# Will this change to a Trainium2 kernel pass its check?

The kernel runs 3 model parts in a row (bitnet, griffin, tinyllama) on the 8 cores of one Trainium2 chip. It is written with Tile and Bass and kept as a source tree under src/, which a build step joins into one file. The check builds it, runs it in the instruction-level simulator with the race detector on, and compares the outputs with a reference. The source before the change passes.

## The change

~~~diff
--- a/src/bitnet/down.py
+++ b/src/bitnet/down.py
@@ -35,7 +35,7 @@
     nc, tokens, bank, (landing, z) = f.nc, slice(128 * h, 128 * (h + 1)), f.banks[(0, 3)[h]], ((b.sum0, g.z0), (b.sum1, g.z1))[h]
     with section(f, f"bitnet_sum{h}") as s:
         if h:
-            spin(f, s, 4, 2)
+            spin(f, s, 2, 2)
         ready = add(f, landing, bank)
         s.finish(f.pe, ready, landing, f.consts.ident)
         nc.vector.wait_ge(f.pe.sem, ready)
--- a/src/griffin/plan.py
+++ b/src/griffin/plan.py
@@ -32,7 +32,7 @@
         f"feed{_h}": ("wide", 16384 + 1024 * _h, [128, 2, 128], F32),
         f"trail{_h}": ("wide", 18432 + 1024 * _h, [128, 2, 128], F32),
         **landing(f"xG{_h}", "pair", 4096 * _h, [128, 4, 2, 128]),
-        **landing(f"uG{_h}", "pair", 8192 + 4096 * _h, [128, 4, 2, 128]),
+        **landing(f"uG{_h}", "side", 4096 * _h, [128, 4, 2, 128]),
         **landing(f"mG{_h}", "wide", 4096 * _h, [128, 4, 2, 128]),
         **landing(f"zG{_h}", "pair", 4096 * _h, [128, 4, 2, 128]),
     })
--- a/src/schedule.py
+++ b/src/schedule.py
@@ -80,7 +80,7 @@
     f.stream.load("behind_z", griffin_loads.branches(f, gw) + griffin_hidden[:2], behind=b.zG2[:1])
     warm.wait(f, "z", 8)
     rows = (g.statsx0, g.row0), (g.statsx1, g.row1)
-    with gather(f, spreads=[g.xG0, g.xG1, *[(t, t) for t, _ in rows]], shares=[b.sum0, b.sum1], hops=3) as wire:
+    with gather(f, spreads=[g.xG0, g.xG1, *[(t, t) for t, _ in rows], g.uG0, g.uG1], shares=[b.sum0, b.sum1], hops=4) as wire:
         gate_up.run(f, b, w)
         down.parts(f, b, w)
         shares(wire, (b.sum0, down.sources(b, 0)), (b.sum1, down.sources(b, 1)))
@@ -94,7 +94,10 @@
         branches.near(f, g, gw)
         down.squares(f, b, g, 1)
         halves(wire, [g.xG1], [g.z1], "s0 s1 h0", rows[1])
+        branches.run(f, g, gw)
+        halves(wire, (g.uG0, g.uG1), (g.u0, g.u1), "s0 h0 s1 h1")
     f.stream.load("keys_values", tiny_loads.keys_values(f, tw), engine=f.nc.gpsimd)
+    warm.wait(f, "u", 2, bank=2)
 def shared_head(m):
     half = lambda x, r: x[..., TOKENS_HALF * (r % 2) : TOKENS_HALF * (r % 2 + 1)]
     return Piece(m.mixG2, m.mix2[:], place=lambda t, r, far: half(t[:, r % 4 // 2], r), part=half)
@@ -109,10 +112,6 @@
     order = [(die, i) for i in range(len(sums)) for die in (0, 1)]
     wire.hops([Share(*one) for one in sums], order)
 def griffin(f, b, bw, g, w, e, t, tw):
-    with gather(f, spreads=[g.uG0, g.uG1]) as wire:
-        branches.run(f, g, w)
-        halves(wire, (g.uG0, g.uG1), (g.u0, g.u1), "s0 h0 s1 h1")
-        warm.wait(f, "u", 3, bank=2)
     with gather(f, spreads=[g.mG0, g.mG1, g.zG0, g.zG1, (g.statsz, g.statsz)], hops=2) as wire:
         gates.run(f, g, w)
         halves(wire, (g.mG0, g.mG1), (g.m0, g.m1), "s0 h0 s1 h1")
~~~

## Review

The diff moves the uG gather from its own gather block in griffin into the earlier block of src/schedule.py, and moves uG0 and uG1 from the region pair to side. The first question is what src/schedule.py orders around these hunks: which blocks, halves, loads and waits stand before and after the moved lines.

~~~text
$ cat -n src/schedule.py | sed -n '50,129p'
50	    down.clear_repeats(f, w)
51	    f.ids.read(f.nc.gpsimd)
52	    f.ids.read(f.nc.vector)
53	    f.stream.load("bitnet_heads", bitnet_loads.heads(f, w))
54	    vectors.turn(f, True)
55	    lift.run(f, m, w)
56	    f.stream.fine = True
57	    heads = [Piece(m.mixG0, m.mix0[:]), Piece(m.mixG1, m.mix1[:]), shared_head(m)]
58	    with gather(f, spreads=[m.mixG0, m.mixG1, m.mixG2, b.zG0, b.zG1, b.zG2, (b.stats, b.stats)], hops=4, spares=[m.spare[:]], local=[m.kvG]) as wire:
59	        large, small = bitnet_loads.out_weights(f, w), bitnet_loads.own_columns(f, m) + vectors.rest_loads(f, 2)
60	        attend.first(f, m, w, [small[0], large[0], *small[1:3], large[1], small[3]])
61	        f.stream.load("bitnet_gate", hidden, share=HALF)
62	        f.stream.load("bitnet_lower", lower, share=THIN)
63	        spare = (f.consts.zero[:16, :8], m.spare)
64	        wire.hops([Piece((m.kvG, m.kvG), m.kv[:], place=lambda t, r, far: t[:], senders=SOURCES, spare=spare, local=True)], [(1, 0)])
65	        attend.step(f, m, w)
66	        wire.hops(heads[:1], [(1, 0), (2, 0)])
67	        attend.last_two(f, m)
68	        wire.hops(heads[1:], [(1, 0), (1, 1), (2, 0), (2, 1)])
69	        f.ids.read(f.nc.tensor)
70	        mix_out.early(f, m, w, 0)
71	        lift.turn_own(f, m)
72	        vectors.turn(f, False)
73	        prepare.taps(f, g)
74	        prepare.run(f, g)
75	        warm.wait(f, "mix1", 3)
76	        mix_out.early(f, m, w, 1)
77	        warm.wait(f, "mix2", 2)
78	        mix_out.last(f, m, b, w)
79	        exchange(wire, (b.zG0, b.zG1, b.zG2), (b.z0, b.z1, b.z2), squares=(b.stats, b.row))
80	    f.stream.load("behind_z", griffin_loads.branches(f, gw) + griffin_hidden[:2], behind=b.zG2[:1])
81	    warm.wait(f, "z", 8)
82	    rows = (g.statsx0, g.row0), (g.statsx1, g.row1)
83	    with gather(f, spreads=[g.xG0, g.xG1, *[(t, t) for t, _ in rows]], shares=[b.sum0, b.sum1], hops=3) as wire:
84	        gate_up.run(f, b, w)
85	        down.parts(f, b, w)
86	        shares(wire, (b.sum0, down.sources(b, 0)), (b.sum1, down.sources(b, 1)))
87	        late = griffin_loads.gate_r(f, gw) + griffin_loads.gate_i(f, gw) + griffin_loads.out(f, gw) + griffin_hidden[2:]
88	        f.stream.load("griffin_weights", late + griffin_loads.down(f, gw), behind=[b.sum1], share=THIN)
89	        down.total(f, b, g, 0)
90	        down.squares(f, b, g, 0)
91	        halves(wire, [g.xG0], [g.z0], "s0 s1 h0", rows[0])
92	        down.total(f, b, g, 1)
93	        down.keep_rest(f, b)
94	        branches.near(f, g, gw)
95	        down.squares(f, b, g, 1)
96	        halves(wire, [g.xG1], [g.z1], "s0 s1 h0", rows[1])
97	    f.stream.load("keys_values", tiny_loads.keys_values(f, tw), engine=f.nc.gpsimd)
98	def shared_head(m):
99	    half = lambda x, r: x[..., TOKENS_HALF * (r % 2) : TOKENS_HALF * (r % 2 + 1)]
100	    return Piece(m.mixG2, m.mix2[:], place=lambda t, r, far: half(t[:, r % 4 // 2], r), part=half)
101	def exchange(wire, landings, sources, squares, small=False, **more):
102	    pieces = [Piece(landing, source[:], small=small) for landing, source in zip(landings, sources)]
103	    order = [(1, i) for i in range(len(pieces) + 1)] + [(2, i) for i in range(len(pieces)) if not small]
104	    wire.hops(pieces + [row(*squares)], order, **more)
105	def halves(wire, landings, sources, order, *rows):
106	    pieces = [Piece(landing, source[:]) for landing, source in zip(landings, sources)] + [row(*one) for one in rows]
107	    wire.hops(pieces, [("sh".index(step[0]) + 1, int(step[1])) for step in order.split()])
108	def shares(wire, *sums):
109	    order = [(die, i) for i in range(len(sums)) for die in (0, 1)]
110	    wire.hops([Share(*one) for one in sums], order)
111	def griffin(f, b, bw, g, w, e, t, tw):
112	    with gather(f, spreads=[g.uG0, g.uG1]) as wire:
113	        branches.run(f, g, w)
114	        halves(wire, (g.uG0, g.uG1), (g.u0, g.u1), "s0 h0 s1 h1")
115	        warm.wait(f, "u", 3, bank=2)
116	    with gather(f, spreads=[g.mG0, g.mG1, g.zG0, g.zG1, (g.statsz, g.statsz)], hops=2) as wire:
117	        gates.run(f, g, w)
118	        halves(wire, (g.mG0, g.mG1), (g.m0, g.m1), "s0 h0 s1 h1")
119	        f.ids.read(f.nc.scalar)
120	        down.rest_parts(f, b, bw, range(4), (5, 6, 1, 2))
121	        griffin_mix_out.run(f, g, w, b.y, 0)
122	        down.rest_parts(f, b, bw, range(4, 7), (7, 4, 5))
123	        griffin_mix_out.squares(f, g, 0)
124	        griffin_mix_out.run(f, g, w, b.y, 1)
125	        down.rest_parts(f, b, bw, range(7, 8), (6,))
126	        griffin_mix_out.squares(f, g, 1)
127	        halves(wire, (g.zG0, g.zG1), (g.zz0, g.zz1), "s0 h0 s1 s2 h1", (g.statsz, g.row))
128	    keys, values = tiny_loads.past(f, e)
129	    f.stream.load("caches", [keys] + tiny_loads.queries(f, tw) + [values], share=THIN)
~~~

The diff also changes one line of the placement table in src/griffin/plan.py. The question is which other tiles of that table lie in pair, side and wide, at which offsets, and what the table says about their sizes.

~~~text
$ cat -n src/griffin/plan.py | sed -n '1,75p'
1	from src.common.arena import F32, landing
2	PLAN = {
3	    "diag": ("fix", 3200, [128, 2, 4, 128]),
4	    "soft": ("fix", 5248, [128, 2], F32),
5	    "half_r": ("fix", 5280, [128, 2], F32),
6	    "half_i": ("fix", 5312, [128, 2], F32),
7	    "bsum": ("fix", 5344, [128, 2], F32),
8	    "tmp": ("fix", 5376, [128, 2], F32),
9	    "statsx0": ("fix", 1280, [8, 128], F32),
10	    "statsx1": ("fix", 1792, [8, 128], F32),
11	    "statsz": ("last", 16384, [8, 256], F32),
12	    "row": ("last", 18432, [1, 256], F32),
13	    "row0": ("last", 18432, [1, 128], F32),
14	    "row1": ("last", 18944, [1, 128], F32),
15	}
16	for _h in (0, 1):
17	    PLAN.update({
18	        f"m{_h}": ("work", 512 * _h, [128, 2, 128]),
19	        f"zz{_h}": ("work", 1024 + 512 * _h, [128, 2, 128]),
20	        f"sq{_h}": ("work", 3840 + 512 * _h, [128, 2, 128]),
21	        f"z{_h}": ("work", 4864 + 512 * _h, [128, 2, 128]),
22	        f"yy{_h}": ("work", 4864 + 512 * _h, [128, 2, 128]),
23	        f"rbc{_h}": ("work", 5888 + 512 * _h, [128, 128], F32),
24	        f"p{_h}": ("deep", 15360 + 544 * _h, [128, 2, 131]),
25	        f"u{_h}": ("deep", 16448 + 512 * _h, [128, 2, 128]),
26	        f"side{_h}": ("deep", 17472 + 512 * _h, [128, 2, 128]),
27	        f"x1{_h}": ("work", 11840 + 1024 * _h, [128, 2, 128], F32),
28	        f"branch{_h}": ("deep", 18496 + 1024 * _h, [128, 2, 128], F32),
29	        f"keep{_h}": ("deep", 18496 + 1024 * _h, [128, 2, 128], F32),
30	        f"rest{_h}": ("deep", 20544 + 1024 * _h, [128, 2, 128], F32),
31	        f"open{_h}": ("deep", 22592 + 1024 * _h, [128, 2, 128], F32),
32	        f"feed{_h}": ("wide", 16384 + 1024 * _h, [128, 2, 128], F32),
33	        f"trail{_h}": ("wide", 18432 + 1024 * _h, [128, 2, 128], F32),
34	        **landing(f"xG{_h}", "pair", 4096 * _h, [128, 4, 2, 128]),
35	        **landing(f"uG{_h}", "pair", 8192 + 4096 * _h, [128, 4, 2, 128]),
36	        **landing(f"mG{_h}", "wide", 4096 * _h, [128, 4, 2, 128]),
37	        **landing(f"zG{_h}", "pair", 4096 * _h, [128, 4, 2, 128]),
38	    })
39	    PLAN[f"sum{_h}"] = ("wide", 4096 * _h, [128, 8, 256])
40	    for _j in range(4):
41	        PLAN[f"part{_h}{_j}"] = ("pair", 4096 + 8192 * _h + 1024 * _j, [128, 2, 256])
42	    for _i, _n in enumerate(("t", "gel", "v")):
43	        PLAN[f"{_n}{_h}"] = ("tail", 15360 + 1024 * (3 * _h + _i), [128, 2, 128], F32)
44	    for _j in (0, 1):
45	        PLAN[f"hid{_h}{_j}"] = ("work", (3072, 0, 2048, 2560)[2 * _h + _j], [128, 2, 128])
46	WEIGHTS = {
47	    "wu": ("last", 0, 2, 256),
48	    "wy": ("last", 8192, 2, 256),
49	    "wr": ("stem", 19968, 2, 256),
50	    "wi": ("stem", 0, 2, 256),
51	    "wo": ("stem", 8192, 2, 256),
52	    "wmg": ("front", 0, 2, 512),
53	    "wmu": ("front", 16384, 2, 512),
54	}
55	WEIGHTS = {f"{n}{j}": (zone, at + 16 * cols * j, [128, 8, cols]) for n, (zone, at, count, cols) in WEIGHTS.items() for j in range(count)}
56	for _k in range(4):
57	    WEIGHTS[f"wmd{_k}"] = ("side", 4096 * _k, [128, 2048])
~~~

The reads showed uG0 and uG1 now at side 0 and 4096, and wmd0 to wmd3 at side 4096 times k. The line 88 load, which includes griffin_loads.down, stands before the new uG hop at line 98. The question is who else lies in side, and where wmd tiles are made and read.

~~~text
$ grep -rnE '"side"|wmd|wd\b|uG|griffin_hidden|def landing|keep_rest|rest_parts' src
src/griffin/gates.py:13:            landing = (g.uG0, g.uG1)[h]
src/griffin/down.py:13:    hids, weights = ((g.hid00, g.hid01), (g.hid10, g.hid11))[h], (w.wmd0, w.wmd1, w.wmd2, w.wmd3)
src/griffin/plan.py:35:        **landing(f"uG{_h}", "pair", 8192 + 4096 * _h, [128, 4, 2, 128]),
src/griffin/plan.py:57:    WEIGHTS[f"wmd{_k}"] = ("side", 4096 * _k, [128, 2048])
src/griffin/loads.py:20:    return [(t, [(cut(t[:, :]), cut(src[128 * k : 128 * (k + 1), :]))]) for k, t in enumerate((w.wmd0, w.wmd1, w.wmd2, w.wmd3))]
src/griffin/hand_back.py:5:def landing(f):
src/schedule.py:41:    griffin_hidden = griffin_loads.hidden(f, gw)
src/schedule.py:80:    f.stream.load("behind_z", griffin_loads.branches(f, gw) + griffin_hidden[:2], behind=b.zG2[:1])
src/schedule.py:87:        late = griffin_loads.gate_r(f, gw) + griffin_loads.gate_i(f, gw) + griffin_loads.out(f, gw) + griffin_hidden[2:]
src/schedule.py:93:        down.keep_rest(f, b)
src/schedule.py:112:    with gather(f, spreads=[g.uG0, g.uG1]) as wire:
src/schedule.py:114:        halves(wire, (g.uG0, g.uG1), (g.u0, g.u1), "s0 h0 s1 h1")
src/schedule.py:120:        down.rest_parts(f, b, bw, range(4), (5, 6, 1, 2))
src/schedule.py:122:        down.rest_parts(f, b, bw, range(4, 7), (7, 4, 5))
src/schedule.py:125:        down.rest_parts(f, b, bw, range(7, 8), (6,))
src/common/arena.py:10:    "side": 16384,
src/common/arena.py:42:def landing(name, zone, at, shape, dtype=BF16):
src/bitnet/down.py:55:def keep_rest(f, b):
src/bitnet/down.py:56:    with section(f, "bitnet_keep_rest") as s:
src/bitnet/down.py:60:def rest_parts(f, b, w, owners, banks):
src/bitnet/plan.py:73:    WEIGHTS[f"wo{_i}"] = ("side", 7680 * _i, [128, 10, 384])
src/bitnet/plan.py:76:    WEIGHTS[f"wd{_j}"] = ("tail", 5120 * _j, [128, 2560])
src/bitnet/hand_back.py:5:def landing(f):
~~~

The same reads left open what griffin_loads.down, called on line 88 of src/schedule.py, really loads. The question here is which tiles that function and its neighbours name, and in what order.

~~~text
$ cat -n src/griffin/loads.py | sed -n '1,50p'
1	from src.common.stream import near_far
2	def piece(f, t, name, j, count):
3	    return near_far(f, t, f.ins[name], lambda rows: rows.rearrange("(r j p) c -> j p r c", j=count, p=128)[j])
4	def pieces(f, tensors, name):
5	    return [piece(f, t, name, j, len(tensors)) for j, t in enumerate(tensors)]
6	def branches(f, w):
7	    u, y = pieces(f, (w.wu0, w.wu1), "griffin_w_u"), pieces(f, (w.wy0, w.wy1), "griffin_w_y")
8	    return [u[0], y[0], u[1], y[1]]
9	def gate_r(f, w):
10	    return pieces(f, (w.wr0, w.wr1), "griffin_w_r")
11	def gate_i(f, w):
12	    return pieces(f, (w.wi0, w.wi1), "griffin_w_i")
13	def out(f, w):
14	    return pieces(f, (w.wo0, w.wo1), "griffin_w_o")
15	def hidden(f, w):
16	    g, u = pieces(f, (w.wmg0, w.wmg1), "griffin_w_mgate"), pieces(f, (w.wmu0, w.wmu1), "griffin_w_mup")
17	    return [g[0], u[0], g[1], u[1]]
18	def down(f, w):
19	    src, cut = f.ins["griffin_w_mdown"], lambda x: x.rearrange("p (a c) -> p a c", c=512)
20	    return [(t, [(cut(t[:, :]), cut(src[128 * k : 128 * (k + 1), :]))]) for k, t in enumerate((w.wmd0, w.wmd1, w.wmd2, w.wmd3))]
~~~

The reads did not show how a placement such as side 0 becomes memory, nor how overlapping tiles wait. The question is where arena and stream are defined, so that the code deciding reuse can be opened next.

~~~text
$ grep -rnE '^def |^class |^    def |^from src.common.arena' src/common
src/common/sums.py:1:def leave(f, s, bank, part, ready, engine, owner=None):
src/common/sums.py:7:def add(f, landing, bank):
src/common/ids.py:1:class Ids:
src/common/ids.py:2:    def __init__(self, nc):
src/common/ids.py:4:    def read(self, *engines):
src/common/ids.py:7:    def pid(self, engine):
src/common/ids.py:12:    def half(self, engine):
src/common/ids.py:14:    def pair(self, engine):
src/common/ids.py:16:    def die(self, engine, other=False):
src/common/tokens.py:1:from src.common.arena import narrow
src/common/tokens.py:2:def turn_back(f, s, chunk, rows, bank, out):
src/common/norm.py:3:def inverse_root(f, out, total, width):
src/common/norm.py:10:def squares_row(f, s, groups, row, width, bank, used, at=0):
src/common/norm.py:25:def spread(f, out, stats, at):
src/common/warm.py:2:def spin(f, s, count, bank):
src/common/warm.py:7:def wait(f, name, count, bank=7):
src/common/arena.py:16:def _starts():
src/common/arena.py:23:class Arena:
src/common/arena.py:24:    def __init__(self, nc, stack):
src/common/arena.py:29:    def place(self, name, zone, at, shape, dtype=BF16):
src/common/arena.py:35:    def place_all(self, prefix, table):
src/common/arena.py:37:class Places:
src/common/arena.py:38:    def __init__(self, tensors):
src/common/arena.py:42:def landing(name, zone, at, shape, dtype=BF16):
src/common/arena.py:47:def narrow(bank, cols):
src/common/lines.py:2:class Line:
src/common/lines.py:3:    def __init__(self, tc, name):
src/common/lines.py:5:    def up(self, inst, by=1):
src/common/lines.py:9:class Section:
src/common/lines.py:10:    def __init__(self):
src/common/lines.py:12:    def finish(self, line, value, *tensors):
src/common/lines.py:15:def section(f, name):
src/common/frame.py:2:from src.common.arena import Arena
src/common/frame.py:6:class Frame:
src/common/frame.py:7:    def __init__(self, tc, ins, outs, stack):
src/common/frame.py:16:    def place(self, prefix, table):
src/common/stream.py:7:def near_far(f, t, src, view, cols=slice(None), out=slice(None), engine=None):
src/common/stream.py:14:class Stream:
src/common/stream.py:15:    def __init__(self, f):
src/common/stream.py:22:    def issue(self, s, loads, after=None, engine=None, share=WIDE):
(69 lines in all)
~~~

Hazard A: line 88 of src/schedule.py fills wmd0 and wmd1 at side 0 to 8191, where uG0 and uG1 now land. Other hazards: B, the wire with hops=4; C, the gates section reading uG; D, bank 2. First for A: does src/common/stream.py wait by tensor, by sum1, or by queue?

~~~text
$ cat -n src/common/stream.py | sed -n '1,60p'
1	from concourse import bass
2	from src.common.lines import Line, section
3	RING = 8
4	WIDE = 16384
5	HALF = 8192
6	THIN = 4096
7	def near_far(f, t, src, view, cols=slice(None), out=slice(None), engine=None):
8	    half, parts = src.shape[0] // 2, []
9	    for other in (False, True):
10	        rows = src[bass.ds(f.ids.die(engine or f.nc.sync, other) * half, half), cols]
11	        n = t.shape[1] // 2
12	        parts.append((t[:, n * other : n * (other + 1), out], view(rows)))
13	    return (t, parts)
14	class Stream:
15	    def __init__(self, f):
16	        self.f = f
17	        self.ring = [Line(f.tc, f"load{i}") for i in range(RING)]
18	        self.gate = Line(f.tc, "gate")
19	        self.soft = Line(f.tc, "soft")
20	        self.turn = 0
21	        self.fine = False
22	    def issue(self, s, loads, after=None, engine=None, share=WIDE):
23	        engine = engine or self.f.nc.sync
24	        if after and loads:
25	            engine.wait_ge(after[0].sem, after[1])
26	        for tensor, parts in loads:
27	            if engine is self.f.nc.gpsimd:
28	                line = self.soft
29	            else:
30	                line = self.ring[self.turn % RING]
31	                self.turn += 1
32	                if line.at:
33	                    engine.wait_ge(line.sem, line.at)
34	            for out, src in (piece for part in parts for piece in self.pieces(*part, share)):
35	                line.up(engine.dma_start(out=out, in_=src), 16)
36	            s.finish(line, line.at, tensor)
37	    def pieces(self, out, src, share):
38	        if not self.fine or len(out.shape) != 3 or out.shape[0] < 64:
39	            return [(out, src)]
40	        rows, row = out.shape[1], out.shape[0] // 16 * out.shape[2] * 2
41	        count = min(rows, max(1, round(rows * row / share)))
42	        cuts = max(1, row // share) if count == rows else 1
43	        spans, width = [slice(rows * k // count, rows * (k + 1) // count) for k in range(count)], out.shape[2] // cuts
44	        return [(out[:, span, width * c : width * (c + 1)], src[:, span, width * c : width * (c + 1)]) for span in spans for c in range(cuts)]
45	    def load(self, name, loads, engine=None, behind=(), share=WIDE):
46	        with section(self.f, name) as s:
47	            if behind:
48	                sp = self.f.nc.sync
49	                s.finish(self.gate, self.gate.up(sp.keepalive_nop([sp.lower_ap(t[:]) for t in behind])), *behind)
50	            self.issue(s, loads, engine=engine, share=share)
~~~

Lines 22-36 and 45-50 of src/common/stream.py issue the loads with ring waits and one keepalive on the behind tiles, so nothing in them names uG. For hazard A: does src/common/arena.py tell Tile that two placements share bytes, and how large is a landing?

~~~text
$ cat -n src/common/arena.py | sed -n '1,55p'
1	from concourse import mybir
2	BF16, F32 = mybir.dt.bfloat16, mybir.dt.float32
3	BYTES = {BF16: 2, F32: 4}
4	SIZES = {
5	    "fix": 6144,
6	    "stem": 28160,
7	    "front": 32768,
8	    "work": 14336,
9	    "wide": 21120,
10	    "side": 16384,
11	    "pair": 16384,
12	    "deep": 34816,
13	    "tail": 21504,
14	    "last": 21184,
15	}
16	def _starts():
17	    out, at = {}, 0
18	    for zone, size in SIZES.items():
19	        out[zone] = at
20	        at += size
21	    return out, at
22	STARTS, TOTAL = _starts()
23	class Arena:
24	    def __init__(self, nc, stack):
25	        self.nc = nc
26	        self.base = (nc.sbuf_base + 31) // 32 * 32
27	        stack.enter_context(nc.sbuf_tensor("arena", [128, TOTAL + 32], mybir.dt.uint8))
28	        self.banks = [nc.alloc_psum_tensor(f"bank{i}", [128, 512], F32) for i in range(8)]
29	    def place(self, name, zone, at, shape, dtype=BF16):
30	        size = BYTES[dtype]
31	        for n in shape[1:]:
32	            size *= n
33	        assert at % 32 == 0 and at + size <= SIZES[zone], f"{name}: {at} + {size} is past the end of {zone}"
34	        return self.nc.alloc_sbuf_tensor_at(name, list(shape), dtype, offset=self.base + STARTS[zone] + at)
35	    def place_all(self, prefix, table):
36	        return Places({name: self.place(f"{prefix}_{name}", *row) for name, row in table.items()})
37	class Places:
38	    def __init__(self, tensors):
39	        self.__dict__.update(tensors)
40	        for name in [n[:-5] for n in tensors if n.endswith("_near")]:
41	            self.__dict__[name] = (tensors[name + "_near"], tensors[name + "_far"])
42	def landing(name, zone, at, shape, dtype=BF16):
43	    size = BYTES[dtype]
44	    for n in shape[1:]:
45	        size *= n
46	    return {f"{name}_near": (zone, at, shape, dtype), f"{name}_far": (zone, at + size, shape, dtype)}
47	def narrow(bank, cols):
48	    return bank[:, : cols // 2].bitcast(BF16)
~~~

src/common/arena.py lines 29-34 place tensors at fixed addresses, with an assert on alignment and bounds, and a landing holds near and far of 2048 bytes, so uG0 and uG1 fill side 0 to 8191. For A and B: where are gather and hops?

~~~text
$ grep -rnE 'def gather|class Gather|class Wire|def hops|def section|critical|keepalive|spreads|inner_|tile_|free_|barrier|remote|\.finish\(' src
src/main.py:6:def tile_stack_bitnet_griffin_tinyllama_kernel(tc, ins, outs):
src/griffin/gates.py:17:            s.finish(f.pe, fed, *landing)
src/griffin/gates.py:19:        s.finish(f.pe, fed, w.wr0, w.wi0, w.wr1, w.wi1)
src/griffin/gates.py:24:    s.finish(f.act, n, bias, bank)
src/griffin/gates.py:56:    s.finish(f.act, f.act.at, keep)
src/griffin/gates.py:57:    s.finish(f.dve, at, u, m, keep, rest, gates, feeds, g.trail0, trail, side, g.soft)
src/griffin/down.py:22:        s.finish(f.pe, f.pe.at, *weights, *hids)
src/griffin/down.py:26:    s.finish(f.pe, ready, landing, f.consts.ident)
src/griffin/down.py:29:    s.finish(f.dve, n, bank, x1, y)
src/griffin/down.py:37:        s.finish(f.act, n, t.z)
src/griffin/down.py:39:        s.finish(f.act, f.act.at, g.yy1, f.vectors.cols)
src/griffin/mix_out.py:14:        s.finish(f.pe, ready, w.wo0, w.wo1, *landing)
src/griffin/mix_out.py:20:        s.finish(f.dve, n, bank, residual, x1, f.vectors.cols)
src/griffin/mix_out.py:21:        s.finish(f.act, at, z, x1, f.vectors.cols)
src/griffin/mix_out.py:26:        s.finish(f.act, f.act.at, x1)
src/griffin/branches.py:14:        s.finish(f.dve, f.dve.at, f.vectors.cols, g.p0)
src/griffin/branches.py:17:        s.finish(f.pe, f.pe.at, w.wu0, w.wy0, w.wu1, w.wy1, g.xG0[0], f.banks[U[0]], f.banks[Y[0]])
src/griffin/branches.py:30:        s.finish(f.pe, f.pe.at, w.wu0, w.wy0, w.wu1, w.wy1, g.xG0[1], *g.xG1)
src/griffin/branches.py:42:    s.finish(f.pe, summed, stats, f.consts.ones32)
src/griffin/branches.py:43:    s.finish(f.act, normed, bank, f.consts.eps)
src/griffin/branches.py:53:    s.finish(f.dve, n, bank)
src/griffin/branches.py:62:    s.finish(f.pe, n, p, g.diag)
src/griffin/branches.py:66:    s.finish(f.act, n, u, bank, g.bsum)
src/griffin/branches.py:71:    s.finish(f.dve, n, bank, rbc)
src/griffin/branches.py:75:    s.finish(f.act, n, x, side, f.vectors.cols)
src/griffin/prepare.py:10:        s.finish(f.dve, f.dve.at, g.diag, f.consts.ident, f.vectors.cols)
src/griffin/prepare.py:34:        s.finish(f.act, f.act.at, g.tmp, c.one)
src/griffin/prepare.py:35:        s.finish(f.dve, f.dve.at, g.soft, g.half_r, g.half_i, g.bsum, g.tmp, f.vectors.cols)
src/griffin/hand_back.py:16:        s.finish(f.pe, f.pe.at, y, f.consts.ident)
src/griffin/hand_back.py:17:        s.finish(f.act, f.act.at, own, f.banks[bank])
src/griffin/gate_up.py:15:        s.finish(f.pe, ready, g.zG0[0], g.zG1[0])
src/griffin/gate_up.py:21:        s.finish(f.pe, f.pe.at, f.banks[BANKS[0][1]])
src/griffin/gate_up.py:28:    s.finish(f.pe, ready, (g.zG0, g.zG1)[h][1], w.wmg0, w.wmu0, w.wmg1, w.wmu1)
src/griffin/gate_up.py:40:    s.finish(f.pe, summed, g.statsz, f.consts.ones32)
src/griffin/gate_up.py:41:    s.finish(f.act, normed, bank, f.consts.eps)
src/griffin/gate_up.py:55:    s.finish(f.act, n, t)
src/griffin/gate_up.py:56:    s.finish(f.dve, at, out, t, gel, v, rbc, bank)
src/schedule.py:58:    with gather(f, spreads=[m.mixG0, m.mixG1, m.mixG2, b.zG0, b.zG1, b.zG2, (b.stats, b.stats)], hops=4, spares=[m.spare[:]], local=[m.kvG]) as wire:
src/schedule.py:83:    with gather(f, spreads=[g.xG0, g.xG1, *[(t, t) for t, _ in rows]], shares=[b.sum0, b.sum1], hops=3) as wire:
src/schedule.py:112:    with gather(f, spreads=[g.uG0, g.uG1]) as wire:
(135 lines in all)
~~~

The listing stopped at 40 of 135 lines, so it did not show the definitions of gather and hops. It does show many s.finish calls that name tensors. For A and B: in which file are gather, hops and section, and what Tile calls do they make?

~~~text
$ grep -rnE 'import .*gather|def (gather|hops|section|finish)|\btc\.|@contextmanager|tile_critical|release' src
src/griffin/hand_back.py:20:    with f.tc.If(f.ids.pid(sp) < 1):
src/griffin/gate_up.py:26:def finish(f, g, w, s, h, j, ready):
src/schedule.py:8:from src.common.exchange import Piece, Share, gather, row
src/schedule.py:36:    with f.tc.manual_schedule(engines=ORDERED):
src/schedule.py:170:    with f.tc.If(f.ids.pid(f.nc.sync) < 1):
src/common/lines.py:4:        self.sem, self.at = tc.alloc_semaphore(name), 0
src/common/lines.py:12:    def finish(self, line, value, *tensors):
src/common/lines.py:14:@contextmanager
src/common/lines.py:15:def section(f, name):
src/common/lines.py:20:    with f.tc.tile_critical(name=name, done=s.done):
src/common/frame.py:8:        self.tc, self.nc, self.ins, self.outs = tc, tc.nc, ins, outs
src/common/exchange.py:16:    def hops(self, pieces, order, home=(), filled=(), settle=False):
src/common/exchange.py:20:        for arm in self.f.tc.SwitchCoreId(POOL, n=128):
src/common/exchange.py:81:@contextmanager
src/common/exchange.py:82:def gather(f, spreads=(), home=(), hops=1, spares=(), shares=(), local=()):
src/common/exchange.py:85:    with f.tc.collective(replica_groups=GROUP, shared_outs=outs, sems=3 * len(spreads) + len(shares) + len(local) + hops * (1 + bool(home)), stream=f.gathers % 2) as cc:
src/bitnet/down.py:32:def finish(f, b, w, s):
src/bitnet/hand_back.py:21:    with f.tc.If(f.ids.pid(sp) < 1):
~~~

src/common/exchange.py lines 82-85 hold gather, which opens a collective with shared_outs and a semaphore count; src/common/lines.py line 20 makes each section a tile_critical. For A and B: when does the collective claim its landings, and what do hops wait on and increment?

~~~text
$ cat -n src/common/exchange.py | sed -n '14,93p'
14	    def __init__(self, f, cc):
15	        self.f, self.cc, self.sems = f, cc, iter(cc.sems)
16	    def hops(self, pieces, order, home=(), filled=(), settle=False):
17	        cc = self.cc
18	        sems = [[next(self.sems) if take else None for take in p.sems] for p in pieces]
19	        homed, read = next(self.sems) if home else None, next(self.sems)
20	        for arm in self.f.tc.SwitchCoreId(POOL, n=128):
21	            rank = arm.logical % 8
22	            mates, others, sent = [rank ^ 1, rank ^ 2, rank ^ 3], [rank ^ 4, rank ^ 5, rank ^ 6, rank ^ 7], []
23	            def send(source, *ends):
24	                cc.remote_dma_fused([bass.RemoteDMATransfer(dma_engine_mask=mask, srcs=[bass.Src(*own or [source])], dsts=dsts) for mask, dsts, *own in ends], local_sem=read)
25	                sent.append(([own[0] for _, _, *own in ends if own] or [source], sum(bits(mask) for mask, *_ in ends)))
26	            for hop, i in [step for step in order if not isinstance(pieces[step[1]], Share)]:
27	                p, (crossed, beside, beyond) = pieces[i], sems[i]
28	                if hop == 1:
29	                    source, slot, far = p.of(rank), p.slot(rank, 0), p.slot(rank, 1)
30	                    around = [bass.Dst(slot, write_sem=beside.sem)] + [there(arm, mate, slot, beside) for mate in mates]
31	                    if p.local:
32	                        send(source, (ALL, around))
33	                    elif p.small:
34	                        send(source, (FAR, [there(arm, other, far, beyond) for other in others]), (NEAR, around))
35	                    else:
36	                        send(source, (FAR, [there(arm, rank ^ 4, far, crossed)]))
37	                        send(source, (ALL, around))
38	                else:
39	                    slot = p.slot(rank ^ 4, 1)
40	                    cc.wait_inc(crossed, bits(FAR), acquire=[slot], block_collective=True)
41	                    send(slot, (ALL, [there(arm, mate, slot, beyond) for mate in mates]))
42	            for p, own in zip(pieces, sems):
43	                if not isinstance(p, Share):
44	                    spares = [p.slot(r, 0) for r in range(8) if r not in p.senders]
45	                    cc.wait_inc(own[1], 4 * bits(NEAR if p.small else ALL), acquire=[p.near[:], *spares], block_collective=settle)
46	                    if p.local:
47	                        continue
48	                    cc.wait_inc(own[2], 4 * bits(FAR) if p.small else 3 * bits(ALL), acquire=[p.far[:], *spares], block_collective=settle)
49	            for die, i in [step for step in order if isinstance(pieces[step[1]], Share)]:
50	                p, (arrived,), slot = pieces[i], sems[i], pieces[i].landing[:, rank]
51	                for flip in range(4):
52	                    r = 4 * die + (rank % 4 ^ flip)
53	                    to = bass.Dst(slot, write_sem=arrived.sem) if r == rank else there(arm, r, slot, arrived)
54	                    send(None, (NEAR if r // 4 == rank // 4 else FAR, [to], p.part(r)))
55	            for place, source in home:
56	                to = bass.Dst(place(rank), write_sem=homed.sem) if rank == 0 else there(arm, 0, place(rank), homed)
57	                send(source, (ALL if rank < 4 else FAR, [to]))
58	            for p, own in zip(pieces, sems):
59	                if isinstance(p, Share):
60	                    cc.wait_inc(own[0], 4 * (bits(NEAR) + bits(FAR)), acquire=[p.landing[:]])
61	            if rank == 0 and home:
62	                cc.wait_inc(homed, len(home) * (4 * bits(ALL) + 4 * bits(FAR)), acquire=filled)
63	            cc.wait_inc(read, sum(n for _, n in sent), acquire_for_writing=[source for sources, _ in sent for source in sources])
64	class Share:
65	    sems = (1,)
66	    def __init__(self, landing, sources):
67	        self.landing, self.parts = landing, [t[:, k] for t in sources for k in range(t.shape[1])]
68	    def part(self, r):
69	        return self.parts[r]
70	class Piece:
71	    def __init__(self, landing, source, place=lambda t, r, far: t[:, r % 4], part=lambda source, r: source, senders=range(8), spare=None, small=False, local=False):
72	        (self.near, self.far), self.source, self.place, self.part = landing, source, place, part
73	        self.senders, self.spare, self.small, self.local = senders, spare, small, local
74	        self.sems = (0, 1, 0) if local else (1, 1, 1)
75	    def of(self, r):
76	        return self.part(self.source, r) if r in self.senders else self.spare[0]
77	    def slot(self, r, far):
78	        return self.place(self.far if far else self.near, r, far) if r in self.senders else self.spare[1][:, r]
79	def row(landing, source):
80	    return Piece((landing, landing), source[:1, :], place=lambda t, r, far: t[4 * far + r % 4 : 4 * far + r % 4 + 1], small=True)
81	@contextmanager
82	def gather(f, spreads=(), home=(), hops=1, spares=(), shares=(), local=()):
83	    f.gathers += 1
84	    outs = [t[:] for near, far in spreads for t in ([near] if near is far else [near, far])] + [*home, *spares, *[t[:] for t in (*shares, *local)]]
85	    with f.tc.collective(replica_groups=GROUP, shared_outs=outs, sems=3 * len(spreads) + len(shares) + len(local) + hops * (1 + bool(home)), stream=f.gathers % 2) as cc:
86	        yield Wire(f, cc)
~~~

Exchange lines 84-85 hand all landings, now including uG at side 0 to 8191, to the collective as it opens; lines 45-48 acquire the landings of uG in hops. The wmd load falls between. For A and B: what do the libraries say happens to a foreign write to shared_outs in that span?

~~~text
$ grep -rnE 'shared_outs|shared_out' lib/concourse
(library or docs, not printed)
~~~

The grep points to lib/concourse/tile.py lines 671, 692 and 969, among others, for the collective; none printed what a foreign write in the span does. Around line 969: is a write without acquire ordered, refused or left unordered?

~~~text
$ cat -n lib/concourse/tile.py | sed -n '940,1019p'
(library or docs, not printed)
~~~

Lines 940-1019 of lib/concourse/tile.py did not show how a foreign write to shared_outs is treated, so that stays open. The placement lines do show uG0 and uG1 on wmd0 and wmd1, with the load between claim and arrival. Does the check report that overlap, and as which failure?

## Verdict

1. The change moves uG0 and uG1 to side, opens their gather at src/schedule.py:83 instead of line 112, and cuts warm spins.
2. Bytes: src/griffin/plan.py:35 with src/common/arena.py:42-46 gives near and far of 4*2*128*2 = 2048 bytes each, so uG0 and uG1 fill side 0 to 8191. src/griffin/plan.py:57 puts wmd0 and wmd1 (2048*2 = 4096 bytes each) on the same bytes.
3. Before: uG lay in pair 8192 to 16383, away from wmd.
4. Now: the collective claims uG at line 83, line 88 then loads wmd0 and wmd1 (src/griffin/loads.py:18-20) on the sync queue, and the peers send u later. src/common/stream.py:22-36 and 45-50 wait on the ring and on sum1; no wait there names uG. src/common/exchange.py:36-48 sends uG and acquires it at the receiver, which likely does not hold a peer's write behind this core's wmd load.
5. Even in a lucky order, src/griffin/down.py:13 takes wmd0 and wmd1 after u has overwritten them, likely a bad read; the unordered writes come first.
6. Semaphores: 3*6+2+4 = 24 instead of 3*4+2+3 = 17, fewer than the 3*7+1+4 = 26 of line 58. Open: the capacity when collectives overlap, the use of bank 2 by the warm spins, and whether Tile turns the overlap into a cycle.
7. The wmd overlap weighs most: data race.

Forecast: data race.

## The check

~~~text
tile_stack_bitnet_griffin_tinyllama.py: 45 modules, 1930 lines
E   concourse.bass_interp.WorkerRaceCondition: Worker process crashed during simulation: 1 (exit code 1), 2 (exit code 1), 3 (exit code 1), 4 (exit code 1), 5 (exit code 1), 6 (exit code 1), 7 (exit code 1), 8 (exit code 1)
E   Worker 1 raised bass_rust.RaceCondition: Multi-core race on timed_kernel/griffin_uG0_near_225: prior op issued by core 0, current op issued by core 3 (detected on core 0)
E   WRITE(timed_kernel/griffin_uG0_near_225) without proper synchronization with prior op WRITE(timed_kernel/griffin_w_wmd0_289) that updates load0 to 432, but this WRITE only waited on load0 >= 240. The prior op is SDMA packets on HWDGE queue of SP (qSPDynamicHW) engines 0,1,2,3,4,5,6,7,8,9,10,11,12,13,14,15 (#203 on engine 0).
E   Prior Instruction I-9837 :  SP DMACopy out=[dt.bfloat16@timed_kernel/griffin_w_wmd0_289_set+768:[[2048, 128], [1, 256]]] in=[dt.bfloat16@griffin_w_mdown_set+768:[[2048, 128], [1, 256]]] queue=qSPDynamicHW mode=Copy oob_is_err=True cce_op=AluOpType.bypass single_packet=False ant_dge_precooked=True  update:S[load0]+=16 layer=timed_kernel
E   Current Instruction I-12812 :  PL RemoteDMAHostgenTriggerAnt wait:S[load0]>=496 out=[dt.bfloat16@timed_kernel/griffin_uG0_near_225_set+768:[[1024, 128], [1, 256]], dt.bfloat16@timed_kernel/griffin_uG0_near_225_set+768:[[1024, 128], [1, 256]], dt.bfloat16@timed_kernel/griffin_uG0_near_225_set+768:[[1024, 128], [1, 256]], dt.bfloat16@timed_kernel/griffin_uG0_near_225_set+768:[[1024, 128], [1, 256]]] in=[dt.bfloat16@timed_kernel/griffin_u0_214_set:[[256, 128], [1, 256]]] local_sem_update=SyncUpdate(sync_type='semaphore', id=138, ant_name='collective_23_88', update_mode='sem-add-imm', update_value=16, update_reg=None) dma_engine_masks=[65535] alu_ops=[0] n_srcs=[1] n_dsts=[4] dst_core_ids=[256, 6, 5, 4] dst_routing_ids=[0, 0, 0, 0] dst_write_sems=[133, 133, 133, 133] dst_write_sem_names=['collective_18_88', 'collective_18_88', 'collective_18_88', 'collective_18_88'] src_core_ids=[256] src_read_sems=[256] src_read_sem_names=['']  layer=timed_kernel
E   Prior WRITE AP: PhysicalAccessPattern(ap=[[2048, 128], [1, 256]], offset=768, dtype=dt.bfloat16, dynamic_ap_info=None, memref='timed_kernel/griffin_w_wmd0_289', memsetref='timed_kernel/griffin_w_wmd0_289_set', shape_register=None, bass_ap=None)
E   Current WRITE AP: PhysicalAccessPattern(ap=[[1024, 128], [1, 256]], offset=768, dtype=dt.bfloat16, dynamic_ap_info=None, memref='timed_kernel/griffin_uG0_near_225', memsetref='timed_kernel/griffin_uG0_near_225_set', shape_register=None, bass_ap=None)
E   Shadow view of prior WRITE:1218
E   Shadow view of current WRITE:1218
E   Prior Instruction Traceback:
E     File "test_sim_stack_bitnet_griffin_tinyllama.py", line 1161, in test_tile_stack_bitnet_griffin_tinyllama
E       _rtest()
E     File "test_sim_stack_bitnet_griffin_tinyllama.py", line 867, in test_tile_stack_bitnet_griffin_tinyllama
E       _ret = tile_stack_bitnet_griffin_tinyllama_kernel(tc, ins, outs)
E     File "src/main.py:8, in tile_stack_bitnet_griffin_tinyllama_kernel
E       schedule__run(common_frame__Frame(tc, ins, outs, stack))
E     File "src/schedule.py:37, in schedule__run
E       schedule__bitnet(f, m, b, w, g, gw, e, tw)
E     File "src/schedule.py:88, in schedule__bitnet
E       f.stream.load("griffin_weights", late + griffin_loads__down(f, gw), behind=[b.sum1], share=common_stream__THIN)
E     File "src/common/stream.py:50, in load
E       self.issue(s, loads, engine=engine, share=share)
E     File "src/common/stream.py:35, in issue
E       line.up(engine.dma_start(out=out, in_=src), 16)
E   Current Instruction Traceback:
E     File "test_sim_stack_bitnet_griffin_tinyllama.py", line 1161, in test_tile_stack_bitnet_griffin_tinyllama
E       _rtest()
E     File "test_sim_stack_bitnet_griffin_tinyllama.py", line 867, in test_tile_stack_bitnet_griffin_tinyllama
E       _ret = tile_stack_bitnet_griffin_tinyllama_kernel(tc, ins, outs)
E     File "src/main.py:8, in tile_stack_bitnet_griffin_tinyllama_kernel
E       schedule__run(common_frame__Frame(tc, ins, outs, stack))
E     File "src/schedule.py:37, in schedule__run
E       schedule__bitnet(f, m, b, w, g, gw, e, tw)
E     File "src/schedule.py:98, in schedule__bitnet
E       schedule__halves(wire, (g.uG0, g.uG1), (g.u0, g.u1), "s0 h0 s1 h1")
E     File "src/schedule.py:110, in schedule__halves
E       wire.hops(pieces, [("sh".index(step[0]) + 1, int(step[1])) for step in order.split()])
E     File "src/common/exchange.py:37, in hops
E       send(source, (common_exchange__ALL, around))
E     File "src/common/exchange.py:24, in send
...
E       send = self.tc.nc.gpsimd.remote_dma_fused(
E     File "concourse/bass.py", line 778, in checked
E   (The other workers' errors are in this exception's `raised`, and on stderr.)
1 failed
~~~

## Finding the cause

The check reports the race on griffin_uG0_near against griffin_w_wmd0: the line 88 load wrote side and a peer sent uG0 onto the same bytes without waiting for that load, so the overlap fires. A cure can load wmd once uG has been read. Which engine reads uG in the gates sections, and does s.finish close both landings and both halves?

~~~text
$ cat -n src/griffin/gates.py | sed -n '1,60p'
1	from concourse import mybir
2	from src.common.lines import section
3	from src.common.tables import EXPS, LOGS, ROOTS, load
4	from src.griffin.feed import feed, pair, side_by_side
5	ACT, OP = mybir.ActivationFunctionType, mybir.AluOpType
6	FLOOR = 2.0**-60
7	R, I = (5, 7), (6, 4)
8	def run(f, g, w):
9	    with section(f, "griffin_gates") as s:
10	        for h in (0, 1):
11	            load(f, EXPS)
12	            r, i = side_by_side(f.banks[R[h]]), side_by_side(f.banks[I[h]])
13	            landing = (g.uG0, g.uG1)[h]
14	            for far in (0, 1):
15	                opened = f.pe.up(feed(f, r, (w.wr0, w.wr1), landing, far, first=not far, last=bool(far)))
16	                fed = f.pe.up(feed(f, i, (w.wi0, w.wi1), landing, far, first=not far, last=bool(far)))
17	            s.finish(f.pe, fed, *landing)
18	            recur(f, g, s, h, opened, fed)
19	        s.finish(f.pe, fed, w.wr0, w.wi0, w.wr1, w.wi1)
20	def gate(f, s, bank, out, bias, ready):
21	    f.nc.scalar.wait_ge(f.pe.sem, ready)
22	    for i in (0, 1):
23	        n = f.act.up(f.nc.scalar.activation(out=out[:, i, :], in_=pair(bank)[:, i], func=ACT.Tanh, bias=bias[:, i : i + 1], scale=0.5))
24	    s.finish(f.act, n, bias, bank)
25	    return n
26	def recur(f, g, s, h, opened, fed):
27	    nc = f.nc
28	    keep, rest, gates, feeds, trail = ((g.keep0, g.rest0, g.open0, g.feed0, g.trail0), (g.keep1, g.rest1, g.open1, g.feed1, g.trail1))[h]
29	    u, side, m = ((g.u0, g.side0, g.m0), (g.u1, g.side1, g.m1))[h]
30	    nc.vector.wait_ge(f.act.sem, gate(f, s, f.banks[R[h]], keep, g.half_r, opened))
31	    soft = g.soft[:].unsqueeze(2).broadcast_to([128, 2, 128])
32	    n = f.dve.up(nc.vector.scalar_tensor_tensor(out=keep[:], in0=keep[:], scalar=1.0, in1=soft, op0=OP.add, op1=OP.mult))
33	    gated = gate(f, s, f.banks[I[h]], gates, g.half_i, fed)
34	    nc.scalar.wait_ge(f.dve.sem, n)
35	    kept = f.act.up(nc.scalar.activation(out=keep[:], in_=keep[:], func=ACT.Exp))
36	    load(f, ROOTS)
37	    nc.vector.wait_ge(f.act.sem, kept)
38	    at = f.dve.up(nc.vector.scalar_tensor_tensor(out=rest[:], in0=keep[:], scalar=-1.0, in1=keep[:], op0=OP.mult, op1=OP.mult))
39	    nc.vector.wait_ge(f.dve.sem, at)
40	    at = f.dve.up(nc.vector.tensor_scalar(out=rest[:], in0=rest[:], scalar1=1.0, scalar2=FLOOR, op0=OP.add, op1=OP.max))
41	    nc.scalar.wait_ge(f.dve.sem, at)
42	    rooted = f.act.up(nc.scalar.activation(out=rest[:], in_=rest[:], func=ACT.Sqrt, scale=0.25))
43	    if h:
44	        load(f, LOGS)
45	    nc.vector.wait_ge(f.act.sem, gated)
46	    at = f.dve.up(nc.vector.scalar_tensor_tensor(out=feeds[:], in0=gates[:], scalar=1.0, in1=u[:], op0=OP.add, op1=OP.mult))
47	    nc.vector.wait_ge(f.dve.sem, at)
48	    nc.vector.wait_ge(f.act.sem, rooted)
49	    at = f.dve.up(nc.vector.tensor_tensor(out=feeds[:], in0=feeds[:], in1=rest[:], op=OP.mult))
50	    nc.vector.wait_ge(f.dve.sem, at)
51	    for i in (0, 1):
52	        start = g.trail0[:, i, 127:128] if h else 0.0
53	        at = f.dve.up(nc.vector.tensor_tensor_scan(out=trail[:, i, :], data0=keep[:, i, :], data1=feeds[:, i, :], initial=start, op0=OP.mult, op1=OP.add))
54	    nc.vector.wait_ge(f.dve.sem, at)
55	    at = f.dve.up(nc.vector.tensor_tensor(out=m[:], in0=trail[:], in1=side[:], op=OP.mult))
56	    s.finish(f.act, f.act.at, keep)
57	    s.finish(f.dve, at, u, m, keep, rest, gates, feeds, g.trail0, trail, side, g.soft)
~~~

A later load of wmd would also stand at a new place in the sync queue and in the ring of src/common/stream.py. Which loads and griffin down calls does the whole of src hold, so that a place after the gates and before griffin down can be chosen?

~~~text
$ grep -rnE 'stream\.(load|issue)|nc\.sync|griffin_down|griffin_gate_up|griffin_loads' src
src/griffin/down.py:33:    with section(f, "griffin_down1") as s:
src/griffin/down.py:41:    with section(f, "griffin_down0") as s:
src/griffin/hand_back.py:19:    half, sp = slice(128 * h, 128 * (h + 1)), f.nc.sync
src/schedule.py:12:from src.griffin import down as griffin_down
src/schedule.py:13:from src.griffin import gate_up as griffin_gate_up
src/schedule.py:15:from src.griffin import loads as griffin_loads
src/schedule.py:41:    griffin_hidden = griffin_loads.hidden(f, gw)
src/schedule.py:42:    f.stream.load("bitnet_tokens", bitnet_loads.tokens(f, m), engine=f.nc.scalar)
src/schedule.py:43:    f.stream.load("bitnet_first", [vectors.first_load(f)])
src/schedule.py:44:    f.ids.read(f.nc.sync)
src/schedule.py:46:    f.stream.load("bitnet_tables", bitnet_loads.tables(f, m), engine=f.nc.scalar)
src/schedule.py:53:    f.stream.load("bitnet_heads", bitnet_loads.heads(f, w))
src/schedule.py:61:        f.stream.load("bitnet_gate", hidden, share=HALF)
src/schedule.py:62:        f.stream.load("bitnet_lower", lower, share=THIN)
src/schedule.py:80:    f.stream.load("behind_z", griffin_loads.branches(f, gw) + griffin_hidden[:2], behind=b.zG2[:1])
src/schedule.py:87:        late = griffin_loads.gate_r(f, gw) + griffin_loads.gate_i(f, gw) + griffin_loads.out(f, gw) + griffin_hidden[2:]
src/schedule.py:88:        f.stream.load("griffin_weights", late + griffin_loads.down(f, gw), behind=[b.sum1], share=THIN)
src/schedule.py:99:    f.stream.load("keys_values", tiny_loads.keys_values(f, tw), engine=f.nc.gpsimd)
src/schedule.py:128:    f.stream.load("caches", [keys] + tiny_loads.queries(f, tw) + [values], share=THIN)
src/schedule.py:134:        griffin_gate_up.run(f, g, w)
src/schedule.py:135:        griffin_down.parts(f, g, w, 1)
src/schedule.py:136:        shares(wire, (g.sum1, griffin_down.sources(g, 1)))
src/schedule.py:137:        griffin_gate_up.last(f, g, w)
src/schedule.py:139:        griffin_down.parts(f, g, w, 0)
src/schedule.py:140:        shares(wire, (g.sum0, griffin_down.sources(g, 0)))
src/schedule.py:142:        griffin_down.second(f, g, e)
src/schedule.py:154:    f.stream.load("behind_x3", tiny_loads.out(f, w), behind=t.xG)
src/schedule.py:162:        griffin_down.first(f, g)
src/schedule.py:169:    with f.tc.If(f.ids.pid(f.nc.sync) < 1):
src/schedule.py:170:        f.nc.sync.dma_start(out=f.outs[2][:, :], in_=t.yG[:LAST].rearrange("p r c -> p (r c)"))
src/common/stream.py:10:        rows = src[bass.ds(f.ids.die(engine or f.nc.sync, other) * half, half), cols]
src/common/stream.py:23:        engine = engine or self.f.nc.sync
src/common/stream.py:48:                sp = self.f.nc.sync
src/common/vectors.py:22:        pid, pair = f.ids.pid(f.nc.sync), f.ids.pair(f.nc.sync)
src/tinyllama/loads.py:13:        rows = src[bass.ds(f.ids.die(f.nc.sync, bool(other)) * 1024, 1024), :]
src/bitnet/loads.py:14:    x, sp = f.ins["bitnet_x"], f.nc.sync
src/bitnet/loads.py:22:    die, core = f.ids.die(f.nc.sync), f.ids.pid(f.nc.sync) % 4
src/bitnet/loads.py:34:    pid, pair = f.ids.pid(f.nc.sync), f.ids.pair(f.nc.sync)
src/bitnet/hand_back.py:20:    out, sp = f.outs[0], f.nc.sync
src/bitnet/attend.py:83:        f.stream.issue(s, rides, share=HALF)
~~~

The reads showed gates.py lines 10-17 feeding both uG landings to the tensor engine and closing them with s.finish, and griffin_down.parts first standing at src/schedule.py lines 135 and 139. That leaves a span after gates.run for wmd0 and wmd1, the two tiles over uG. Does the check pass with these two loaded there and wmd2 and wmd3 left early?

The message names a write of griffin_w_wmd0 by the sync queue, issued at src/schedule.py:88, and a write of griffin_uG0_near sent by a peer at line 98, on the same bytes. The change set this off at src/griffin/plan.py:35, which moved uG to side 0 to 8191, where plan.py:57 puts wmd0 and wmd1, and at src/schedule.py:83, where the collective claims uG before the load is issued. The sending core waited on its own load0 at 496, but of core 0's load0 its write had only waited for 240, while the wmd0 write brings it to 432. A sender's wait on its own loads says nothing of the receiver's. Had the order held, u would still have replaced the weights. With uG left on these bytes, the order to try is a load of wmd0 and wmd1 after the gates have read uG.

~~~diff
--- a/src/schedule.py
+++ b/src/schedule.py
@@ -85,7 +85,7 @@
         down.parts(f, b, w)
         shares(wire, (b.sum0, down.sources(b, 0)), (b.sum1, down.sources(b, 1)))
         late = griffin_loads.gate_r(f, gw) + griffin_loads.gate_i(f, gw) + griffin_loads.out(f, gw) + griffin_hidden[2:]
-        f.stream.load("griffin_weights", late + griffin_loads.down(f, gw), behind=[b.sum1], share=THIN)
+        f.stream.load("griffin_weights", late + griffin_loads.down(f, gw)[2:], behind=[b.sum1], share=THIN)
         down.total(f, b, g, 0)
         down.squares(f, b, g, 0)
         halves(wire, [g.xG0], [g.z0], "s0 s1 h0", rows[0])
@@ -114,6 +114,7 @@
 def griffin(f, b, bw, g, w, e, t, tw):
     with gather(f, spreads=[g.mG0, g.mG1, g.zG0, g.zG1, (g.statsz, g.statsz)], hops=2) as wire:
         gates.run(f, g, w)
+        f.stream.load("griffin_down_weights", griffin_loads.down(f, w)[:2], share=THIN)
         halves(wire, (g.mG0, g.mG1), (g.m0, g.m1), "s0 h0 s1 h1")
         f.ids.read(f.nc.scalar)
         down.rest_parts(f, b, bw, range(4), (5, 6, 1, 2))
~~~

The check likely passes. The write of wmd0 and wmd1 waits for the tensor engine to finish reading uG, and griffin down reads them later. What remains uncertain is another overlap that the first race hid, or a scheduler objection to a load inside the gather of m and z.

~~~text
tile_stack_bitnet_griffin_tinyllama.py: 45 modules, 1931 lines
Relative error of output 0 in the simulator: 6.164e-03
Relative error of output 1 in the simulator: 7.808e-03
Relative error of output 2 in the simulator: 7.855e-03
1 passed
~~~

The fix was run again with one part left out at a time (lines of the changed kernel):
- src/schedule.py:88: needed; without it: E   concourse.bass_interp.WorkerRaceCondition: Worker process crashed during simulation: 1 (exit code 1), 2 (exit code 1), 3 (exit code 1), 4 (exit code 1), 5 (exit code 1), 7 (exit code 1), 8 (exit c
- src/schedule.py:117: needed; without it: E   concourse.bass_interp.WorkerFailure: Worker process crashed during simulation: 5 (exit code 1), 6 (exit code 1), 7 (exit code 1), 8 (exit code 1)

## Why

In src/griffin/plan.py the change puts uG0 and uG1 on side 0 to 8191, the bytes of wmd0 and wmd1. In src/schedule.py the gather that lists uG opens at line 83, line 88 loads wmd on the sync queue, and the uG sends follow at line 98. The check reported a RaceCondition: core 3's remote write of griffin_uG0_near against core 0's load of griffin_w_wmd0, which brings load0 to 432 where only 240 had been waited for. Loading wmd0 and wmd1 after gates.run passed; with line 88 loading them too, WorkerRaceCondition came back. No run separates the new placement from the moved gather.

In these runs the kernel failed with wmd0 and wmd1 loaded into uG's bytes between the gather's opening and the sends, and passed with these loads only after gates.run.

Read before the verdict: src/schedule.py:50-129, src/griffin/plan.py:1-75, src/griffin/loads.py:1-50, src/common/stream.py:1-60, src/common/arena.py:1-55, src/common/exchange.py:14-93, lib/concourse/tile.py:940-1019.
